# Will this change to a Trainium2 kernel pass its check?

The kernel runs 3 model parts in a row (beit, qwen317, starcoder3) on the 8 cores of one Trainium2 chip. It is written with Tile and Bass and kept as a source tree under src/, which a build step joins into one file. The check builds it, runs it in the instruction-level simulator with the race detector on, and compares the outputs with a reference. The source before the change passes.

## The change

~~~diff
--- a/src/common/stream.py
+++ b/src/common/stream.py
@@ -1,7 +1,7 @@
 RING = 6
 def alloc(k):
-    for r in range(RING):
-        k.s[f"w{r}"] = k.tc.alloc_semaphore(f"w{r}")
+    for n in [f"w{r}" for r in range(RING)] + [f"wt{h}" for h in range(3)]:
+        k.s[n] = k.tc.alloc_semaphore(n)
 def issue(k, first, loads, depth):
     for n, (dst, src, guard) in enumerate(loads):
         load = first + n
@@ -18,4 +18,12 @@
     return [(dst, src, guards.get(n)) for n, (dst, src, _) in enumerate(loads)]
 def need(k, load):
     k.pe.wait_ge(k.s[f"w{load % RING}"], 16 * (load // RING + 1))
+def tail(k, parts, guard):
+    for name, value in guard:
+        k.sp.wait_ge(k.s[name], value)
+    for h, loads in enumerate(parts):
+        for dst, src, _ in loads:
+            k.sp.dma_start(out=dst, in_=src).then_inc(k.s[f"wt{h}"], 16)
+def need_tail(k, h, count):
+    k.pe.wait_ge(k.s[f"wt{h}"], 16 * count)
 
--- a/src/schedule.py
+++ b/src/schedule.py
@@ -29,7 +29,8 @@
     first = stream.issue(k, first, beit.loads(k)[4:] + qwen.loads(k), 4)
     setup.later_loads(k)
     first = stream.issue(k, first, qwen.loads_ffn(k, {0: [("a.op", 5), ("x.q1", 16)], 16: [("mm", 20), ("x.qf1", 16)]}), 5)
-    stream.issue(k, first, star.loads(k, {12: [("mm", 26), ("x.s3g1", 16)]}), 5)
+    stream.issue(k, first, star.loads(k), 5)
+    stream.tail(k, [star.loads_down(k, h) for h in range(3)], [("mm", 26), ("x.s3g1", 16)])
     consts.emit(k)
     t_beit.beit_qkv(k)
     tables.emit(k)
--- a/src/starcoder3/down.py
+++ b/src/starcoder3/down.py
@@ -1,10 +1,8 @@
 from src.common import groups, parts, stream
 from src.starcoder3.config import KH
-from src.starcoder3.plan import W_DN
 def emit(k, j, h, g, v, q):
     if j == 0:
-        for load in W_DN[KH * h : KH * h + KH]:
-            stream.need(k, load)
+        stream.need_tail(k, h, KH)
     groups.begin(k, g)
     k.pe.wait_ge(k.s["tb"], v + 1)
     ps = groups.pair(k, g)
--- a/src/starcoder3/plan.py
+++ b/src/starcoder3/plan.py
@@ -11,12 +11,10 @@
     arena.place(k, [(f"sc{j}", (128, KT, 128), BF) for j in range(CHUNKS)], arena.LIVE, arena.LIVE + 12 * arena.KIB)
     arena.place(k, [("y2g" + n, (128, 1024), BF) for n in THIRDS], arena.LIVE, arena.LIVE + 12 * arena.KIB)
     arena.place(k, [("y2", (128, CHUNKS, 384), BF), ("shid", (128, CHUNKS, 2, 384), BF)], arena.WA, arena.WB)
-def loads(k, guards):
-    up, down = (k.ins["starcoder3_w_" + name].rearrange("(k p) n -> p k n", p=128) for name in ("up", "down"))
-    out = stream.blocks(k["s_wup"], up, KT, 2, HID, HID)
-    for h in range(3):
-        c = slice(h * 1024, h * 1024 + 1024)
-        out += stream.blocks(k["s_wdn"][:, :, c], down[:, :, c], KH, 1, 1024, 1024)
-    return stream.guarded(out, guards)
-W_UP, W_DN = range(52, 64), range(64, 82)
+def loads(k):
+    return stream.blocks(k["s_wup"], k.ins["starcoder3_w_up"].rearrange("(k p) n -> p k n", p=128), KT, 2, HID, HID)
+def loads_down(k, h):
+    c = slice(h * 1024, h * 1024 + 1024)
+    return stream.blocks(k["s_wdn"][:, :, c], k.ins["starcoder3_w_down"].rearrange("(k p) n -> p k n", p=128)[:, :, c], KH, 1, 1024, 1024)
+W_UP = range(52, 64)
 
--- a/src/timeline/starcoder3.py
+++ b/src/timeline/starcoder3.py
@@ -6,6 +6,9 @@
     s_up.emit(k, 0, 28, 9, range(0, 6))
     q_out.total(k, 1, 11)
     s_in.stats(k, 1, 11)
+    k.pool.wait_ge(k.s["x.s3g0"], 16)
+    q_out.collect(k, 0, 10)
+    q_out.collect(k, 1, 11)
     s_up.emit(k, 0, 28, 9, range(6, 12))
     s_in.mean(k, 1, 11)
     s_up.emit(k, 0, 28, 9, range(12, 18))
@@ -14,8 +17,6 @@
     s_up.rows(k, 1)
     s_up.emit(k, 1, 29, 10)
     s_up.turn_hidden(k, 0, 0, 28, 23)
-    q_out.collect(k, 0, 10)
-    q_out.collect(k, 1, 11)
     s_up.turn_hidden(k, 0, 1, 28, 24)
     s_down.emit(k, 0, 0, 30, 24, 18)
     s_down.emit(k, 0, 1, 31, 24, 19)
~~~

## Review

The diff moves the s_wdn loads to a tail on k.sp with semaphores wt0 to wt2 and drops the ring numbering for them. The first hunk is in src/common/stream.py. Which engine issues the ring loads there, which waits precede each load, and how do depth and guards work?

~~~text
$ cat -n src/common/stream.py | sed -n '1,40p'
1	RING = 6
2	def alloc(k):
3	    for r in range(RING):
4	        k.s[f"w{r}"] = k.tc.alloc_semaphore(f"w{r}")
5	def issue(k, first, loads, depth):
6	    for n, (dst, src, guard) in enumerate(loads):
7	        load = first + n
8	        sem = k.s[f"w{load % RING}"]
9	        if load >= depth:
10	            k.sp.wait_ge(k.s[f"w{(load - depth) % RING}"], 16 * ((load - depth) // RING + 1))
11	        for name, value in guard or ():
12	            k.sp.wait_ge(k.s[name], value)
13	        k.sp.dma_start(out=dst, in_=src).then_inc(sem, 16)
14	    return first + len(loads)
15	def blocks(dst, src, kt, step, width, cut=256):
16	    return [(dst[:, a : a + step, c : min(c + cut, width)], src[:, a : a + step, c : min(c + cut, width)], None) for a in range(0, kt, step) for c in range(0, width, cut)]
17	def guarded(loads, guards):
18	    return [(dst, src, guards.get(n)) for n, (dst, src, _) in enumerate(loads)]
19	def need(k, load):
20	    k.pe.wait_ge(k.s[f"w{load % RING}"], 16 * (load // RING + 1))
~~~

Lines 5-14 issue every load on k.sp, wait, once load reaches depth, for the load depth places back, then for the guards; tail keeps the guards but drops the depth wait. From the third hunk: what stands before and after the tail in src/schedule.py, and in which order are the engines' programs emitted?

~~~text
$ cat -n src/schedule.py | sed -n '1,60p'
1	from src import setup
2	from src.beit import mid, plan as beit
3	from src.common import arena, consts, order, stream
4	from src.qwen317 import plan as qwen, tables
5	from src.starcoder3 import plan as star
6	from src.timeline import beit as t_beit, qwen317 as t_qwen, starcoder3 as t_star
7	from src.timeline.outputs import collected
8	def run(k):
9	    nc = k.nc
10	    with arena.slab(nc):
11	        setup.place(k)
12	        setup.semaphores(k)
13	        done = {}
14	        with k.tc.tile_critical(name="stack", done=done):
15	            body(k)
16	            order.finish(k, k.s["d.end"])
17	            for name in ("y0", "y1"):
18	                done[(k.s["d." + name], 1)] = [k.dram[name][:, :]]
19	            for n in star.THIRDS:
20	                done[(k.s["d.y2c" + n], 1)] = [k["y2g" + n][:]]
21	            done[(k.s["d.end"], 5)] = [t[:] for name, t in k.t.items() if not name.startswith("y2g")] + [p[:] for p in k.ps]
22	        for n, name in enumerate(("y0", "y1")):
23	            nc.sync.dma_start(out=k.outs[n][:, :], in_=k.dram[name][:, :], max_dma_last_dim=2048)
24	        for n, name in enumerate(star.THIRDS):
25	            j, h = n // 3, n % 3
26	            nc.sync.dma_start(out=k.outs[2][j * 128 : j * 128 + 128, h * 1024 : h * 1024 + 1024], in_=k["y2g" + name][:])
27	def body(k):
28	    first = setup.first_loads(k)
29	    first = stream.issue(k, first, beit.loads(k)[4:] + qwen.loads(k), 4)
30	    setup.later_loads(k)
31	    first = stream.issue(k, first, qwen.loads_ffn(k, {0: [("a.op", 5), ("x.q1", 16)], 16: [("mm", 20), ("x.qf1", 16)]}), 5)
32	    stream.issue(k, first, star.loads(k, {12: [("mm", 26), ("x.s3g1", 16)]}), 5)
33	    consts.emit(k)
34	    t_beit.beit_qkv(k)
35	    tables.emit(k)
36	    mid.prepare(k)
37	    t_beit.beit_attention(k)
38	    t_beit.beit_ffn(k)
39	    t_qwen.qwen_attention(k)
40	    t_qwen.qwen_ffn(k)
41	    t_star.star_layer(k)
42	    for h in range(3):
43	        collected(k, f"y2c1h{h}", f"x.y2c1h{h}", 1)
44	    for name, count in [("ys", 15), ("hs0", SENDS[0]), ("hs1", SENDS[1])] + [(f"ls{n}", 24 // 5 + (n < 24 % 5)) for n in range(5)]:
45	        k.pool.wait_ge(k.s[name], 16 * count)
46	SENDS = (5, 5)
~~~

Line 32 gave the down loads guards mm 26 and x.s3g1 16 at index 12, the last sp loads of body, emitted before the compute layers. The fifth hunk is in src/starcoder3/plan.py: where do s_wup, s_wdn, y2g and the neighbouring tiles lie, and between which bounds?

~~~text
$ cat -n src/starcoder3/plan.py | sed -n '1,30p'
1	from src.common import arena, stream
2	from src.common.core import BF
3	from src.starcoder3.config import CHUNKS, HID, KH, KT
4	THIRDS = tuple(f"{j}h{h}" for j in range(CHUNKS) for h in range(3))
5	FAR = ("x.s3g0", "x.s3g1") + tuple("x.s3s" + n for n in THIRDS) + tuple("x.y2c" + n for n in THIRDS)
6	def place(k):
7	    arena.place(k, [("s_wup", (128, KT, HID), BF)], arena.WB, arena.WD)
8	    arena.place(k, [("s_wdn", (128, 6, 3072), BF)], arena.WD, arena.OWN)
9	    arena.place(k, [(f"sr{j}", (128, 8, 384), BF) for j in range(CHUNKS)], arena.AGX, arena.RSX)
10	    arena.place(k, [(f"ss{j}", (128, 8, 384), BF) for j in range(CHUNKS)], arena.RSX + 4 * arena.KIB, arena.PART)
11	    arena.place(k, [(f"sc{j}", (128, KT, 128), BF) for j in range(CHUNKS)], arena.LIVE, arena.LIVE + 12 * arena.KIB)
12	    arena.place(k, [("y2g" + n, (128, 1024), BF) for n in THIRDS], arena.LIVE, arena.LIVE + 12 * arena.KIB)
13	    arena.place(k, [("y2", (128, CHUNKS, 384), BF), ("shid", (128, CHUNKS, 2, 384), BF)], arena.WA, arena.WB)
14	def loads(k, guards):
15	    up, down = (k.ins["starcoder3_w_" + name].rearrange("(k p) n -> p k n", p=128) for name in ("up", "down"))
16	    out = stream.blocks(k["s_wup"], up, KT, 2, HID, HID)
17	    for h in range(3):
18	        c = slice(h * 1024, h * 1024 + 1024)
19	        out += stream.blocks(k["s_wdn"][:, :, c], down[:, :, c], KH, 1, 1024, 1024)
20	    return stream.guarded(out, guards)
21	W_UP, W_DN = range(52, 64), range(64, 82)
~~~

Line 32 of src/schedule.py ends the ring loads with star.loads. The last two hunks move q_out.collect earlier and put a k.pool wait on x.s3g0 before it. What is the full statement order around those moves in src/timeline/starcoder3.py?

~~~text
$ cat -n src/timeline/starcoder3.py | sed -n '1,50p'
1	from src.qwen317 import out as q_out
2	from src.starcoder3 import down as s_down, ln_in as s_in, out as s_out, up as s_up
3	from src.timeline.outputs import collected
4	def star_layer(k):
5	    s_up.rows(k, 0)
6	    s_up.emit(k, 0, 28, 9, range(0, 6))
7	    q_out.total(k, 1, 11)
8	    s_in.stats(k, 1, 11)
9	    s_up.emit(k, 0, 28, 9, range(6, 12))
10	    s_in.mean(k, 1, 11)
11	    s_up.emit(k, 0, 28, 9, range(12, 18))
12	    s_in.gather(k, 1, 11, 4)
13	    s_up.emit(k, 0, 28, 9, range(18, 24))
14	    s_up.rows(k, 1)
15	    s_up.emit(k, 1, 29, 10)
16	    s_up.turn_hidden(k, 0, 0, 28, 23)
17	    q_out.collect(k, 0, 10)
18	    q_out.collect(k, 1, 11)
19	    s_up.turn_hidden(k, 0, 1, 28, 24)
20	    s_down.emit(k, 0, 0, 30, 24, 18)
21	    s_down.emit(k, 0, 1, 31, 24, 19)
22	    s_down.emit(k, 0, 2, 32, 24, 20)
23	    s_up.turn_hidden(k, 1, 0, 29, 25)
24	    s_up.turn_hidden(k, 1, 1, 29, 26)
25	    collected(k, "y1", "x.y1", 4)
26	    s_down.emit(k, 1, 0, 33, 26, 21)
27	    for h in range(3):
28	        s_out.emit(k, 0, h, 12)
29	    s_down.emit(k, 1, 1, 34, 26, 22)
30	    for h in range(3):
31	        collected(k, f"y2c0h{h}", f"x.y2c0h{h}", 1)
32	    s_down.emit(k, 1, 2, 35, 26, 23)
33	    for h in range(3):
34	        s_out.emit(k, 1, h, 13)
~~~

Lines 6-13 of src/starcoder3/plan.py put s_wdn from arena.WD to arena.OWN and sc and y2g both at arena.LIVE; src/timeline/starcoder3.py moves collect from line 17 to before line 9, ahead of gather. Which engine, tiles and semaphores do collect and total in q_out use?

~~~text
$ cat -n src/qwen317/out.py | sed -n '1,60p'
1	from src.common import exchange, norms
2	from src.common.core import ALU
3	from src.common.norms import STEPS
4	from src.common.order import after
5	def total(k, j, u):
6	    norms.total(k, u, k[f"qs{j}"], 256, f"x.qs{j}", 4)
7	    i = k.dve.tensor_tensor(out=k["y1"][:, j, :], in0=k.ps[3][:, 512:768], in1=k["qx2"][:, j, :], op=ALU.add)
8	    after(i, k.s["ow.pe"], 3 * u + 1).then_inc(k.s["ow.dv"], 2)
9	def collect(k, j, u):
10	    k.pool.wait_ge(k.s["ow.dv"], STEPS * u + 2)
11	    for h in range(2):
12	        exchange.collect(k, k.dram["y1"][j * 128 : j * 128 + 128, h * 1024 : h * 1024 + 1024], k["y1"][:, j, h * 128 : h * 128 + 128], "x.y1", "ys")
~~~

Lines 9-12 of src/qwen317/out.py put collect on k.pool behind ow.dv, with four exchange.collect calls over both chunks counted on x.y1 and ys. Which engine sends in src/common/exchange.py?

~~~text
$ cat -n src/common/exchange.py | sed -n '1,60p'
1	SCATTER = "R (S t) (c j) -> S (c t) R j"
2	GATHER = "R p f -> S p R f"
3	COLLECT = "R (c t) j -> S (R t) (c j)"
4	FULL = 16
5	def scatter(k, slots, part, recv, sent):
6	    k.pool.remote_dma_broadcast_einops(slots, part, k.s[recv], k.s[sent], rearrange=SCATTER, sizes={"t": 16, "c": 8, "j": 128})
7	def gather(k, every, mine, recv, sent):
8	    k.pool.remote_dma_broadcast_einops(every, mine, k.s[recv], k.s[sent], repeat=GATHER)
9	def collect(k, rows, mine, recv, sent):
10	    k.pool.remote_dma_broadcast_einops(rows, mine, k.s[recv], k.s[sent], repeat=COLLECT, sizes={"t": 16, "c": 8, "j": 128})
~~~

Lines 6-10 of src/common/exchange.py put each exchange on k.pool. Hazards: s_wdn bytes overlapping a live tile, y1 or its buffers read or overwritten out of order, the new pool wait blocking on x.s3g0, wt or ys counts shared. Which lines in src/ name arena.place, x.s3g, y1, ys, W_DN or s_wdn?

~~~text
$ grep -rnE 'arena\.place|x\.s3g|"y1"|"ys"|W_DN|s_wdn|alloc_semaphore|s_in\.' src
src/starcoder3/down.py:3:from src.starcoder3.plan import W_DN
src/starcoder3/down.py:6:        for load in W_DN[KH * h : KH * h + KH]:
src/starcoder3/down.py:12:                  lambda kt, n: k["s_wdn"][:, kt, h * 1024 + n * 512 : h * 1024 + n * 512 + 512], KH)
src/starcoder3/plan.py:5:FAR = ("x.s3g0", "x.s3g1") + tuple("x.s3s" + n for n in THIRDS) + tuple("x.y2c" + n for n in THIRDS)
src/starcoder3/plan.py:7:    arena.place(k, [("s_wup", (128, KT, HID), BF)], arena.WB, arena.WD)
src/starcoder3/plan.py:8:    arena.place(k, [("s_wdn", (128, 6, 3072), BF)], arena.WD, arena.OWN)
src/starcoder3/plan.py:9:    arena.place(k, [(f"sr{j}", (128, 8, 384), BF) for j in range(CHUNKS)], arena.AGX, arena.RSX)
src/starcoder3/plan.py:10:    arena.place(k, [(f"ss{j}", (128, 8, 384), BF) for j in range(CHUNKS)], arena.RSX + 4 * arena.KIB, arena.PART)
src/starcoder3/plan.py:11:    arena.place(k, [(f"sc{j}", (128, KT, 128), BF) for j in range(CHUNKS)], arena.LIVE, arena.LIVE + 12 * arena.KIB)
src/starcoder3/plan.py:12:    arena.place(k, [("y2g" + n, (128, 1024), BF) for n in THIRDS], arena.LIVE, arena.LIVE + 12 * arena.KIB)
src/starcoder3/plan.py:13:    arena.place(k, [("y2", (128, CHUNKS, 384), BF), ("shid", (128, CHUNKS, 2, 384), BF)], arena.WA, arena.WB)
src/starcoder3/plan.py:19:        out += stream.blocks(k["s_wdn"][:, :, c], down[:, :, c], KH, 1, 1024, 1024)
src/starcoder3/plan.py:21:W_UP, W_DN = range(52, 64), range(64, 82)
src/starcoder3/ln_in.py:5:    norms.ln_stats(k, u, [k["y1"][:, j, :]], HALVES)
src/starcoder3/ln_in.py:8:    norms.ln_rows(k, u, [k["y1"][:, j, :]], HALVES, "starcoder3_g_m", "starcoder3_b_m")
src/starcoder3/ln_in.py:12:    exchange.gather(k, k[f"sr{j}"][:], rows, f"x.s3g{j}", f"hs{u % 2}")
src/starcoder3/up.py:7:    unfold.emit(k, k[f"sc{j}"][:], k[f"sr{j}"][:], KT, f"x.s3g{j}", 16)
src/starcoder3/out.py:15:    x = k["y1"][:, j, h % 2 * 128 : h % 2 * 128 + 128]
src/starcoder3/out.py:18:    exchange.collect(k, k[f"y2g{j}h{h}"][:], k["y2"][:, j, c], f"x.y2c{j}h{h}", "ys")
src/qwen317/down.py:3:from src.qwen317.plan import W_DN
src/qwen317/down.py:6:        for load in W_DN[KH * h : KH * h + KH]:
src/qwen317/plan.py:5:OWNED = [("qx2", (128, CHUNKS, 256), F32), ("y1", (128, CHUNKS, 256), BF)]
src/qwen317/plan.py:15:    arena.place(k, ATTEND, arena.WC, arena.WD)
src/qwen317/plan.py:16:    arena.place(k, [("q_wqkv", (128, KT, 512), BF), ("q_wo", (128, HEADS, 2048), BF)], arena.WB, arena.WC)
src/qwen317/plan.py:17:    arena.place(k, [("q_wg", (128, KT, HID), BF), ("q_wu", (128, KT, HID), BF)], arena.WD, arena.OWN)
src/qwen317/plan.py:18:    arena.place(k, [("q_wdn", (128, KH, 2048), BF)], arena.WA, arena.WB)
src/qwen317/plan.py:19:    at = arena.place(k, FFN, arena.LIVE + 8 * arena.KIB, arena.END)
src/qwen317/plan.py:20:    arena.place(k, [("qsil", (128, 2, HALF), BF)], at, arena.END)
src/qwen317/plan.py:21:    arena.place(k, [("qp", (128, CHUNKS, HEADS, 256), BF)], arena.RSX + 14 * arena.KIB, arena.PART)
src/qwen317/plan.py:22:    arena.place(k, [(f"qr{j}", (128, 8, 256), BF) for j in range(CHUNKS)], arena.AGX + 10 * arena.KIB, arena.RSX)
src/qwen317/plan.py:24:        arena.place(k, [(f"qs{j}", (128, 8, 256), BF)], arena.RSX + at * arena.KIB, arena.PART)
src/qwen317/plan.py:39:W_QKV, W_O, W_GU, W_DN = range(12, 20), range(20, 24), range(24, 40), range(40, 52)
src/qwen317/out.py:7:    i = k.dve.tensor_tensor(out=k["y1"][:, j, :], in0=k.ps[3][:, 512:768], in1=k["qx2"][:, j, :], op=ALU.add)
src/qwen317/out.py:12:        exchange.collect(k, k.dram["y1"][j * 128 : j * 128 + 128, h * 1024 : h * 1024 + 1024], k["y1"][:, j, h * 128 : h * 128 + 128], "x.y1", "ys")
src/schedule.py:17:            for name in ("y0", "y1"):
src/schedule.py:22:        for n, name in enumerate(("y0", "y1")):
src/schedule.py:32:    stream.issue(k, first, star.loads(k, {12: [("mm", 26), ("x.s3g1", 16)]}), 5)
src/schedule.py:44:    for name, count in [("ys", 15), ("hs0", SENDS[0]), ("hs1", SENDS[1])] + [(f"ls{n}", 24 // 5 + (n < 24 % 5)) for n in range(5)]:
src/common/stream.py:4:        k.s[f"w{r}"] = k.tc.alloc_semaphore(f"w{r}")
src/common/order.py:7:        k.s[n] = k.tc.alloc_semaphore(n.replace(".", "_"))
(61 lines in all)
~~~

The grep put s_wdn on the arena.WD-to-arena.OWN range of q_wg and q_wu, y1 in OWNED of src/qwen317/plan.py, and gather(j) on x.s3g. The output was cut after 40 of its 61 lines, so it does not show the s_in.gather calls. Where in src/timeline/qwen317.py are gather 0, total and the x.s3g0 sender placed on the pool order?

~~~text
$ cat -n src/timeline/qwen317.py | sed -n '24,80p'
24	    q_oproj.emit(k, 0, 0, 10, 11, 8)
25	    q_qkv.turn_rows(k, 1, 16)
26	    q_scores.matmul(k, 1, 12, 16)
27	    q_scores.exp(k, 1, 12)
28	    q_oproj.emit(k, 0, 1, 10, 13, 9)
29	    mid.total(k, 3, 5)
30	    q_mix.divide(k, 1, 12)
31	    q_mix.emit(k, 1, 17, 14)
32	    mid.mean(k, 3, 5)
33	    q_oproj.emit(k, 1, 0, 14, 15, 10)
34	    q_oproj.emit(k, 1, 1, 14, 16, 11)
35	    mid.gather(k, 3, 5, 2)
36	    down.emit(k, 3, 17, 13, 12)
37	    q_mid.total(k, 0, 6)
38	    q_mid.mean(k, 0, 6)
39	    q_mid.gather(k, 0, 6, 3)
40	    q_mid.total(k, 1, 7)
41	    up.begin(k, 4, 18, 6)
42	    q_mid.mean(k, 1, 7)
43	    up.half(k, 4, 18, 1)
44	    q_mid.gather(k, 1, 7, 3)
45	    up.turn_hidden(k, 4, 18, 18)
46	    gate_up.rows(k, 0)
47	    down.emit(k, 4, 19, 18, 13)
48	    consts.table(k, ACTF.Silu)
49	def qwen_ffn(k):
50	    gate_up.emit(k, 0, 0, 20, 7)
51	    gate_up.rows(k, 1)
52	    gate_up.emit(k, 0, 1, 21, 7)
53	    gate_up.turn_hidden(k, 0, 0, 20, 19)
54	    gate_up.emit(k, 1, 0, 22, 8)
55	    gate_up.turn_hidden(k, 0, 1, 21, 20)
56	    q_down.emit(k, 0, 0, 23, 20, 14)
57	    q_down.emit(k, 0, 1, 24, 20, 15)
58	    gate_up.turn_hidden(k, 1, 0, 22, 21)
59	    for n in (2, 3):
60	        out.total(k, n, n + 6, False)
61	        out.collect(k, n, n + 6)
62	    gate_up.emit(k, 1, 1, 25, 8)
63	    q_out.total(k, 0, 10)
64	    s_in.stats(k, 0, 10)
65	    gate_up.turn_hidden(k, 1, 1, 25, 22)
66	    s_in.mean(k, 0, 10)
67	    q_down.emit(k, 1, 0, 26, 22, 16, range(0, 3))
68	    collected(k, "y0", "x.y0", 5)
69	    s_in.gather(k, 0, 10, 4)
70	    q_down.emit(k, 1, 0, 26, 22, 16, range(3, 6))
71	    q_down.emit(k, 1, 1, 27, 22, 17)
~~~

Line 69 issues gather 0 ahead of star_layer, so all cores send x.s3g0 before the new pool wait, if collected or the helpers do not block; gate_up group 25 on line 62 likely gives mm 26. Still open: limits on DMAs in flight, since tail drops depth, and on remote sends. What do the docs say of limits?

~~~text
$ grep -rnE 'outstanding|in flight|in-flight|ring (is )?full|at most [0-9]+|queue depth|remote_dma_broadcast|256 semaphores|number of semaphores' docs
(library or docs, not printed)
~~~

docs/trainium-docs/programming-models/02-tile.md:171 mentions a reset of remote-DMA descriptor rings. Lines 9-10 of src/qwen317/out.py wait on ow.dv. In src/common, which lines set ow.dv counts, mm increments and arena bounds?

~~~text
$ grep -rnE 'ow\.dv|STEPS|KIB|"mm"|FAR|OWN|k\.pool|WD\b|\bEND\b|def |assert' src/common
src/common/parts.py:5:def pack(k, ps, ready, release, q):
src/common/parts.py:11:def send(k, filled, q, slots, recv):
src/common/parts.py:12:    k.pool.wait_ge(k.s[filled[0]], filled[1])
src/common/turn.py:3:def transposes(k, v, src, blocks):
src/common/turn.py:9:def copy_out(k, v, dst, blocks, act=False):
src/common/turn.py:13:def emit(k, v, dst, src, blocks):
src/common/arena.py:3:KIB = 1024
src/common/arena.py:5:WA = CONST + 17 * KIB
src/common/arena.py:6:WB = WA + 24 * KIB
src/common/arena.py:7:WC = WB + 24 * KIB
src/common/arena.py:8:WD = WC + 12 * KIB
src/common/arena.py:9:OWN = WD + 48 * KIB
src/common/arena.py:10:AGX = OWN + 15 * KIB
src/common/arena.py:11:RSX = AGX + 18 * KIB
src/common/arena.py:12:PART = RSX + 16 * KIB
src/common/arena.py:13:LIVE = PART + 10 * KIB
src/common/arena.py:14:END = CONST + 207 * KIB + 512
src/common/arena.py:15:def size(shape, dtype):
src/common/arena.py:20:def place(k, table, at, limit):
src/common/arena.py:24:        assert at <= limit, (name, at, limit)
src/common/arena.py:26:def banks(k):
src/common/arena.py:28:def turn_bank(k, n):
src/common/arena.py:30:def own_bank(k, a, b):
src/common/arena.py:32:def own_rows(k, a, b):
src/common/arena.py:34:def slab(nc):
src/common/arena.py:35:    return nc.sbuf_tensor("arena", [128, END - CONST], mybir.dt.uint8)
src/common/groups.py:3:def pair(k, g):
src/common/groups.py:5:def free(g):
src/common/groups.py:7:def begin(k, g):
src/common/groups.py:10:def tokens(k, outs, lhs, rhs, kt, first=True, before=None, steps=None):
src/common/groups.py:17:        last.then_inc(k.s["mm"], 1)
src/common/groups.py:18:def add_row(k, out, row):
src/common/core.py:8:    def __init__(self, tc, ins, outs):
src/common/core.py:15:    def __getitem__(self, name):
src/common/stream.py:2:def alloc(k):
src/common/stream.py:5:def issue(k, first, loads, depth):
src/common/stream.py:15:def blocks(dst, src, kt, step, width, cut=256):
src/common/stream.py:17:def guarded(loads, guards):
src/common/stream.py:19:def need(k, load):
src/common/order.py:4:SHARED = RING + ("mm", "tp", "tb", "uf", "ow.pe", "ow.dv", "ow.pl") + tuple(f"ls{n}" for n in range(PARTS)) + ("hs0", "hs1")
(90 lines in all)
~~~

arena.py lines 8-9 give WD to OWN 48 KIB; s_wdn takes 6*3072*2 = 36 KIB, so it lies on q_wg and q_wu from WD and stops before OWN. The output was cut before the norms lines. What ow.dv counts do norms.total, ln_stats and ln_rows leave, and what else is on k.pool?

~~~text
$ cat -n src/common/norms.py | sed -n '1,70p'
1	from src.common import arena
2	from src.common.core import ALU, BF, CORES, F32
3	from src.common.order import after
4	from src.common.vectors import gain
5	STEPS = 12
6	TABLE = [("st6", (128, 3, 18), F32), ("mv", (128, 3, 2), F32), ("sq", (128, 3), F32), ("ms", (128, 6), F32), ("mm", (128, 6), F32), ("ve", (128, 3), F32),
7	         ("rstd", (128, 3), F32), ("xa", (128, 384), F32), ("rows", (128, 384), BF), ("tmp", (128, 384), F32), ("hs", (128, 2, 384), BF)]
8	STATS = 384
9	def total(k, u, slots, w, recv, pieces, steps=1):
10	    k.pe.wait_ge(k.s["ow.dv"], STEPS * u)
11	    k.pe.wait_ge(k.s[recv], 16 * pieces)
12	    for r in range(CORES):
13	        i = k.pe.matmul(arena.own_bank(k, 0, w), k["ident"][:], slots[:, r, :], start=r == 0, stop=r == CORES - 1)
14	    i.then_inc(k.s["ow.pe"], steps)
15	def ln_stats(k, u, rows, blocks):
16	    v, dv, d, n = k.dve, k.s["ow.dv"], STEPS * u, len(rows)
17	    for r, x in enumerate(rows):
18	        for at, h in enumerate(blocks):
19	            i = after(v.bn_stats(out=k["st6"][:, r, at * 6 : at * 6 + 6], in_=x[:, h * 128 : h * 128 + 128]), dv, d + 2)
20	    i.then_inc(dv, 1)
21	    for r in range(n):
22	        i = after(v.bn_aggr(out=k["mv"][:, r, :], in_=k["st6"][:, r, 0 : 6 * len(blocks)]), dv, d + 3)
23	    i.then_inc(dv, 1)
24	    mean, var = k["mv"][:, 0:n, 0], k["mv"][:, 0:n, 1]
25	    after(v.tensor_tensor(out=k["sq"][:, 0:n], in0=mean, in1=mean, op=ALU.mult), dv, d + 4).then_inc(dv, 1)
26	    v.tensor_copy(out=k["ms"][:, 0:n], in_=mean)
27	    after(v.tensor_tensor(out=k["ms"][:, n : 2 * n], in0=k["sq"][:, 0:n], in1=var, op=ALU.add), dv, d + 5).then_inc(dv, 1)
28	def ln_mean(k, u, n, eps):
29	    v, dv, d = k.dve, k.s["ow.dv"], STEPS * u
30	    ps, mm = arena.own_bank(k, STATS, STATS + 2 * n), k["mm"]
31	    k.pe.wait_ge(dv, d + 6)
32	    k.pe.matmul(ps, k["mean8"][:], k["ms"][:, 0 : 2 * n], start=True, stop=True).then_inc(k.s["ow.pe"], 1)
33	    after(v.tensor_copy(out=mm[:, 0 : 2 * n], in_=ps), k.s["ow.pe"], 3 * u + 2).then_inc(dv, 1)
34	    after(v.tensor_tensor(out=k["sq"][:, 0:n], in0=mm[:, 0:n], in1=mm[:, 0:n], op=ALU.mult), dv, d + 7).then_inc(dv, 1)
35	    i = v.scalar_tensor_tensor(out=k["ve"][:, 0:n], in0=mm[:, n : 2 * n], scalar=eps, in1=k["sq"][:, 0:n], op0=ALU.add, op1=ALU.subtract)
36	    after(i, dv, d + 8).then_inc(dv, 1)
37	    power(k, u, n)
38	def power(k, u, n):
39	    i = k.pool.tensor_tensor(out=k["rstd"][:, 0:n], in0=k["ve"][:, 0:n], in1=k["mhalf"][:, 0:n], op=ALU.pow)
40	    after(i, k.s["ow.dv"], STEPS * u + 9).then_inc(k.s["ow.pl"], 1)
41	def ln_rows(k, u, rows, blocks, g, b):
42	    v, dv, w = k.dve, k.s["ow.dv"], 128 * len(blocks)
43	    for r, x in enumerate(rows):
44	        for at, h in enumerate(blocks):
45	            c = slice(at * 128, at * 128 + 128)
46	            i = v.scalar_tensor_tensor(out=k["xa"][:, r * w + at * 128 : r * w + at * 128 + 128], in0=x[:, h * 128 : h * 128 + 128], scalar=k["mm"][:, r : r + 1],
47	                                       in1=gain(k, g)[:, c], op0=ALU.subtract, op1=ALU.mult)
48	    i.then_inc(dv, 1)
49	    v.wait_ge(k.s["ow.pl"], u + 1)
50	    for r in range(len(rows)):
51	        c = slice(r * w, r * w + w)
52	        i = v.scalar_tensor_tensor(out=k["rows"][:, c], in0=k["xa"][:, c], scalar=k["rstd"][:, r : r + 1], in1=gain(k, b), op0=ALU.mult, op1=ALU.add)
53	        after(i, dv, STEPS * u + 10)
54	    i.then_inc(dv, 1)
55	def rms_stats(k, u, x, w):
56	    i = k.dve.scalar_tensor_tensor(out=k["tmp"][:, 0:w], in0=x, scalar=1.0 / w, in1=x, op0=ALU.mult, op1=ALU.mult, accum_out=k["ms"][:, 0:1])
57	    after(i, k.s["ow.dv"], STEPS * u + 2).then_inc(k.s["ow.dv"], 4)
58	def rms_mean(k, u, eps):
59	    ps = arena.own_bank(k, STATS, STATS + 1)
60	    k.pe.wait_ge(k.s["ow.dv"], STEPS * u + 6)
61	    k.pe.matmul(ps, k["mean8"][:], k["ms"][:, 0:1], start=True, stop=True).then_inc(k.s["ow.pe"], 1)
62	    i = k.dve.tensor_scalar(out=k["ve"][:, 0:1], in0=ps, scalar1=eps, scalar2=None, op0=ALU.add)
63	    after(i, k.s["ow.pe"], 3 * u + 2).then_inc(k.s["ow.dv"], 3)
64	    power(k, u, 1)
65	def rms_rows(k, u, x, blocks, g):
66	    k.dve.wait_ge(k.s["ow.pl"], u + 1)
67	    for at, h in enumerate(blocks):
68	        c = slice(at * 128, at * 128 + 128)
69	        i = k.dve.scalar_tensor_tensor(out=k["rows"][:, c], in0=x[:, h * 128 : h * 128 + 128], scalar=k["rstd"][:, 0:1], in1=gain(k, g)[:, c], op0=ALU.mult, op1=ALU.mult)
70	    i.then_inc(k.s["ow.dv"], 2)
~~~

Line 8 of src/qwen317/out.py adds 2 to ow.dv with the y1 add, and norms.total adds nothing to it, so ow.dv likely reaches 12*11+2 only with that add and collect 1 reads written y1; power on k.pool follows. Still open: the new wt and pool wait against src/common/order.py. How are semaphores allocated there, and what does finish wait for?

~~~text
$ cat -n src/common/order.py | sed -n '1,60p'
1	GE = "sem-ge"
2	RING = ("r0", "r1", "r2")
3	PARTS = 5
4	SHARED = RING + ("mm", "tp", "tb", "uf", "ow.pe", "ow.dv", "ow.pl") + tuple(f"ls{n}" for n in range(PARTS)) + ("hs0", "hs1")
5	def alloc(k, names):
6	    for n in names:
7	        k.s[n] = k.tc.alloc_semaphore(n.replace(".", "_"))
8	def alloc_far(k, names):
9	    for n in names:
10	        k.s[n] = k.tc.alloc_semaphore(n.replace(".", "_"), fresh=True)
11	def finish(k, semaphore):
12	    for eng in (k.pe, k.act, k.dve, k.pool, k.sp):
13	        eng.drain().then_inc(semaphore, 1)
14	def after(inst, sem, value):
15	    inst.wait_op(sem, value, GE)
16	    return inst
~~~

src/common/order.py lines 5-13 show semaphores allocated by name, those of alloc_far with fresh=True, and a finish that drains five engines, with no wait on w or wt. Group-to-mm counting in src/common/groups.py and the remote descriptor rings were not fully read and are weighed as open. Does the changed kernel pass the check?

## Verdict

1. The change sends s_wdn loads through a tail on k.sp with wt0 to wt2, without depth waits, and moves both y1 collects ahead of gather 1, behind a k.pool wait on x.s3g0.
2. Overlap: arena.py:8-9 gives WD to OWN 48 KIB; s_wdn takes 36 KIB over q_wg and q_wu. The wait on mm 26 and x.s3g1 stood before the first down load and stands before all tail loads. Timeline/qwen317.py:62 ends gate_up with group 25; groups.py:17 adds 1 to mm, so 26 likely follows it. The lost depth waits named earlier loads, not readers.
3. Counts: need_tail waits for 16*KH on wt h, and the tail puts KH loads on each, so a partial set cannot satisfy it.
4. y1: out.py:8 adds 2 to ow.dv with the y1 add; out.py:10 waits for STEPS*u+2. In norms.py total adds nothing to ow.dv and ln_stats adds only behind d+2, so collect 1 reads written data.
5. Blocking, the weightiest risk: gather 0 (timeline/qwen317.py:69) precedes the new wait on each k.pool. total 1 precedes it too and needs PE and DVE work emitted earlier. power and gather 1 come after it, and x.s3g1 still arrives. No cycle is seen.
6. Open: the limit of remote descriptor rings and the full group count; both likely unchanged in effect. The kernel passes.

Forecast: passes.

## The check

~~~text
tile_stack_beit_qwen317_starcoder3.py: 48 modules, 1337 lines
Relative error of output 0 in the simulator: 3.385e-03
Relative error of output 1 in the simulator: 4.868e-03
Relative error of output 2 in the simulator: 5.447e-03
1 passed
~~~

## What the pass rests on

The check passed with the errors of the three outputs below 5.5e-03, so the changed order holds. The safety likely rests on the tail guard mm 26 with x.s3g1, since s_wdn lies on q_wg and q_wu. How many mm increments does one group make in src/common/groups.py, and where does it stand in PE order?

~~~text
$ cat -n src/common/groups.py | sed -n '1,30p'
1	from src.common.order import RING
2	USED = 7
3	def pair(k, g):
4	    return k.ps[g % 3]
5	def free(g):
6	    return RING[g % 3], 2 * (USED + g // 3)
7	def begin(k, g):
8	    sem, value = free(g)
9	    k.pe.wait_ge(k.s[sem], value)
10	def tokens(k, outs, lhs, rhs, kt, first=True, before=None, steps=None):
11	    for i in steps or range(kt):
12	        if before:
13	            before(i)
14	        for n, out in enumerate(outs):
15	            last = k.pe.matmul(out, lhs(i), rhs(i, n), start=first and i == 0, stop=i == kt - 1)
16	    if i == kt - 1:
17	        last.then_inc(k.s["mm"], 1)
18	def add_row(k, out, row):
19	    k.pe.matmul(out, k["ones"][:, 0:128], row, start=True, stop=False)
~~~

Line 17 adds one to mm at the last matmul of a group, so mm 26 likely follows group 25. For the test the guard must be what holds back the load. Which lines in src/ read q_wg or q_wu, and what else waits on x.s3g1?

~~~text
$ grep -rnE 'q_wg|q_wu|s_wdn|x\.s3g|W_GU' src
src/starcoder3/down.py:10:                  lambda kt, n: k["s_wdn"][:, kt, h * 1024 + n * 512 : h * 1024 + n * 512 + 512], KH)
src/starcoder3/plan.py:5:FAR = ("x.s3g0", "x.s3g1") + tuple("x.s3s" + n for n in THIRDS) + tuple("x.y2c" + n for n in THIRDS)
src/starcoder3/plan.py:8:    arena.place(k, [("s_wdn", (128, 6, 3072), BF)], arena.WD, arena.OWN)
src/starcoder3/plan.py:18:    return stream.blocks(k["s_wdn"][:, :, c], k.ins["starcoder3_w_down"].rearrange("(k p) n -> p k n", p=128)[:, :, c], KH, 1, 1024, 1024)
src/starcoder3/ln_in.py:12:    exchange.gather(k, k[f"sr{j}"][:], rows, f"x.s3g{j}", f"hs{u % 2}")
src/starcoder3/up.py:7:    unfold.emit(k, k[f"sc{j}"][:], k[f"sr{j}"][:], KT, f"x.s3g{j}", 16)
src/qwen317/plan.py:17:    arena.place(k, [("q_wg", (128, KT, HID), BF), ("q_wu", (128, KT, HID), BF)], arena.WD, arena.OWN)
src/qwen317/plan.py:31:    gate, up = (stream.blocks(k[dst], weight(k, name), KT, 2, HID, HID) for dst, name in (("q_wg", "gate"), ("q_wu", "up")))
src/qwen317/plan.py:39:W_QKV, W_O, W_GU, W_DN = range(12, 20), range(20, 24), range(24, 40), range(40, 52)
src/qwen317/gate_up.py:5:from src.qwen317.plan import W_GU
src/qwen317/gate_up.py:12:    before = (lambda kt: [stream.need(k, W_GU[kt // 2 * 2 + n]) for n in range(2)]) if j == 0 and half == 0 else None
src/qwen317/gate_up.py:14:    weights = (k["q_wg"], k["q_wu"])
src/schedule.py:33:    stream.tail(k, [star.loads_down(k, h) for h in range(3)], [("mm", 26), ("x.s3g1", 16)])
src/timeline/starcoder3.py:9:    k.pool.wait_ge(k.s["x.s3g0"], 16)
~~~

The grep shows q_wg and q_wu on lines 17 and 31 of src/qwen317/plan.py and as the weights of line 14 of gate_up.py, and both guards stand on line 33 of src/schedule.py. Either wait of the guard alone likely still orders the tail, so both go. Does the tail without its guard overwrite weights that the gate_up groups still read?

The guard on line 33 of src/schedule.py holds the s_wdn loads until the gate_up groups have read q_wg and q_wu, on whose range from arena.WD s_wdn lies. Gather 1 likely follows those groups through PE order, so x.s3g1 alone would likely order the loads as mm 26 does, and both waits are taken away. The loads then stand behind the up loads on k.sp without a wait of their own, so likely nothing orders them after the PE reads of gate_up: a data race, or a read of bytes that s_wdn has overwritten.

~~~diff
--- a/src/schedule.py
+++ b/src/schedule.py
@@ -30,7 +30,7 @@
     setup.later_loads(k)
     first = stream.issue(k, first, qwen.loads_ffn(k, {0: [("a.op", 5), ("x.q1", 16)], 16: [("mm", 20), ("x.qf1", 16)]}), 5)
     stream.issue(k, first, star.loads(k), 5)
-    stream.tail(k, [star.loads_down(k, h) for h in range(3)], [("mm", 26), ("x.s3g1", 16)])
+    stream.tail(k, [star.loads_down(k, h) for h in range(3)], [])
     consts.emit(k)
     t_beit.beit_qkv(k)
     tables.emit(k)
~~~

The check should fail: the race detector likely names a RaceCondition between a tail load into s_wdn and a PE read of q_wg or q_wu, or the read check reports a potentially conflicting tensor first.

~~~text
tile_stack_beit_qwen317_starcoder3.py: 48 modules, 1337 lines
E   concourse.bass_interp.WorkerRaceCondition: Worker process crashed during simulation: 1 (exit code 1), 2 (exit code 1), 3 (exit code 1), 4 (exit code 1), 5 (exit code 1), 6 (exit code 1), 7 (exit code 1), 8 (exit code 1)
E   Worker 1 raised bass_rust.RaceCondition: Single-core race (core 0)
E   WRITE(timed_kernel/s_wdn_202) without proper synchronization with prior op READ(timed_kernel/q_wg_188) which is PE instruction #683, but this WRITE is only synchronized with PE instructions through #615. The current op is SDMA packets on HWDGE queue of SP (qSPDynamicHW) engines 0,1,2,3,4,5,6,7,8,9,10,11,12,13,14,15 (#104 on engine 0).
E   Prior Instruction I-1804 :  PE Matmult wait:S[uf]>=9 out=[dt.float32@pair1_set:[[1024, 128], [1, 384]]] in=[dt.bfloat16@timed_kernel/q_wg_188_set:[[12288, 128], [1, 384]], dt.bfloat16@timed_kernel/qc1_192_set:[[2048, 128], [1, 128]]] start_tensor_calc=True stop_tensor_calc=False tile_size=(128, 128) tile_position=(0, 0)  layer=timed_kernel
E   Current Instruction I-394 :  SP DMACopy out=[dt.bfloat16@timed_kernel/s_wdn_202_set:[[18432, 128], [1, 1024]]] in=[dt.bfloat16@starcoder3_w_down_set:[[3072, 128], [1, 1024]]] queue=qSPDynamicHW mode=Copy oob_is_err=True cce_op=AluOpType.bypass single_packet=False ant_dge_precooked=True  update:S[wt0]+=16 layer=timed_kernel
E   Prior READ AP: PhysicalAccessPattern(ap=[[12288, 128], [1, 384]], offset=0, dtype=dt.bfloat16, dynamic_ap_info=None, memref='timed_kernel/q_wg_188', memsetref='timed_kernel/q_wg_188_set', shape_register=None, bass_ap=None)
E   Current WRITE AP: PhysicalAccessPattern(ap=[[18432, 128], [1, 1024]], offset=0, dtype=dt.bfloat16, dynamic_ap_info=None, memref='timed_kernel/s_wdn_202', memsetref='timed_kernel/s_wdn_202_set', shape_register=None, bass_ap=None)
E   Shadow view of prior READ:991
E   Shadow view of current WRITE:9
E   Prior Instruction Traceback:
E     File "test_sim_stack_beit_qwen317_starcoder3.py", line 1161, in test_tile_stack_beit_qwen317_starcoder3
E       _rtest()
E     File "test_sim_stack_beit_qwen317_starcoder3.py", line 867, in test_tile_stack_beit_qwen317_starcoder3
E       _ret = tile_stack_beit_qwen317_starcoder3_kernel(tc, ins, outs)
E     File "src/main.py:12, in tile_stack_beit_qwen317_starcoder3_kernel
E       schedule__run(common_core__Core(tc, ins, outs))
E     File "src/schedule.py:15, in schedule__run
E       schedule__body(k)
E     File "src/schedule.py:41, in schedule__body
E       timeline_qwen317__qwen_ffn(k)
E     File "src/timeline/qwen317.py:54, in timeline_qwen317__qwen_ffn
E       qwen317_gate_up__emit(k, 1, 0, 22, 8)
E     File "src/qwen317/gate_up.py:15, in qwen317_gate_up__emit
E       common_groups__tokens(k, [ps[:, 0:qwen317_config__HALF], ps[:, 512 : 512 + qwen317_config__HALF]], lambda kt: k[f"qc{j}"][:, kt, :], lambda kt, n: weights[n][:, kt, c], qwen317_config__KT, True, before)
E     File "src/common/groups.py:15, in common_groups__tokens
E       last = k.pe.matmul(out, lhs(i), rhs(i, n), start=first and i == 0, stop=i == kt - 1)
E   Current Instruction Traceback:
E     File "test_sim_stack_beit_qwen317_starcoder3.py", line 1161, in test_tile_stack_beit_qwen317_starcoder3
E       _rtest()
E     File "test_sim_stack_beit_qwen317_starcoder3.py", line 867, in test_tile_stack_beit_qwen317_starcoder3
E       _ret = tile_stack_beit_qwen317_starcoder3_kernel(tc, ins, outs)
E     File "src/main.py:12, in tile_stack_beit_qwen317_starcoder3_kernel
E       schedule__run(common_core__Core(tc, ins, outs))
E     File "src/schedule.py:15, in schedule__run
E       schedule__body(k)
E     File "src/schedule.py:33, in schedule__body
E       common_stream__tail(k, [starcoder3_plan__loads_down(k, h) for h in range(3)], [])
E     File "src/common/stream.py:26, in common_stream__tail
E       k.sp.dma_start(out=dst, in_=src).then_inc(k.s[f"wt{h}"], 16)
E   caused by RuntimeError: in instruction I-394: OpDebugInfo(OpDebugInfoData { op_name: None, tensorizer_id: None, filename: Some("tile_stack_beit_qwen317_starcoder3.py"), lineno: Some(95), bass_funcname: Some("common_stream__tail"), kernel_name: Some("test_tile_stack_beit_qwen317_starcoder3:timed_kernel"), 
E   (The other workers' errors are in this exception's `raised`, and on stderr.)
1 failed
~~~

## Why

src/starcoder3/plan.py places s_wdn from arena.WD, and src/qwen317/plan.py places q_wg and then q_wu from there too. In the changed kernel the guard on line 33 of src/schedule.py makes k.sp wait for mm 26 and x.s3g1 before the first s_wdn load, and that kernel passed. With both waits removed, worker 1 raised RaceCondition: a tail load into s_wdn, counted on wt0, was not ordered after a PE read of q_wg in gate_up group 22. The runs do not show whether one of the two waits alone would suffice, nor do they isolate the moved y1 collects, the x.s3g0 wait or the wt counts.

With the s_wdn loads behind mm 26 and x.s3g1 on k.sp the kernel passed, in the ring as in the tail; with both waits gone from the tail it raced.

Read before the verdict: src/common/stream.py:1-40, src/schedule.py:1-60, src/starcoder3/plan.py:1-30, src/timeline/starcoder3.py:1-50, src/qwen317/out.py:1-60, src/common/exchange.py:1-60, src/timeline/qwen317.py:24-80, src/common/norms.py:1-70, src/common/order.py:1-60.
